# Will this change to a Trainium2 kernel pass its check?

The kernel runs 4 model parts in a row (aimv2, gmlpb, mamba370, rnnt) on the 8 cores of one Trainium2 chip. It is written with Tile and Bass and kept as a source tree under src/, which a build step joins into one file. The check builds it, runs it in the instruction-level simulator with the race detector on, and compares the outputs with a reference. The source before the change passes.

## The change

~~~diff
--- a/src/common/exchange.py
+++ b/src/common/exchange.py
@@ -1,7 +1,7 @@
 from concourse import mybir
 from concourse.replica_groups import get_cc_xor_peer_info
 CORES = [list(range(8))]
-ENGINES = 3 * 16 + 4 * 8
+ENGINES = 4 * 16 + 4 * 8
 def send(k, *moves):
     with k.tc.collective(replica_groups=CORES, shared_outs=[m[0] for m in moves], sems=len(moves)) as cc:
         for sem, (out, src, pattern) in zip(cc.sems, moves):
@@ -15,12 +15,9 @@
         for arm in k.tc.SwitchCoreId([mybir.EngineType.Pool], n=128):
             rank = arm.logical % 8
             peer = get_cc_xor_peer_info(arm.logical, rank, node_id_4=arm.node_id_4)
-            if rank == 0:
-                cc.wait_entry_barrier(synchronizes=[s[0] for s in sets])
             for sem, (buffer, parts) in zip(cc.sems, sets):
+                for place, src in parts:
+                    cc.remote_dma(place(rank), src, remote_sem=sem, pid=peer.peer_pid, routing_id=peer.peer_routing_id, dma_engine_mask=peer.peer_dma_mask)
                 if rank == 0:
                     cc.wait_inc(sem, len(parts) * ENGINES, acquire=[buffer])
-                    continue
-                for place, src in parts:
-                    cc.remote_dma(place(rank), src, remote_sem=sem, pid=peer.peer_pid, routing_id=peer.peer_routing_id, dma_engine_mask=peer.peer_dma_mask)
 
--- a/src/common/outputs.py
+++ b/src/common/outputs.py
@@ -1,5 +1,5 @@
 from src.common import exchange
-from src.common.dims import A, AB, ABC, BF16, CORES, D, SEQ, STEPS
+from src.common.dims import A, AB, ABC, BF16, CORES, D, SEQ
 def on_first(k):
     return k.tc.If(k.core == 0)
 def gather(k, *sources):
@@ -11,31 +11,21 @@
     part = lambda g, h, j: (lambda rank: g[rank, :, 128 * j:128 * j + 128], y3[32 * j:32 * j + 32, h, :])
     exchange.to_first(k, *[(g[:], [part(g, h, j) for j in range(4)]) for h, g in enumerate(out)])
     return out
-def _others(out):
-    return out.rearrange("(i c j) f -> c i (j f)", c=CORES, j=SEQ)[1:]
-def store(k, out, g, own, rows):
+def _rows(out):
+    return out.rearrange("(i c j) f -> c i (j f)", c=CORES, j=SEQ)
+def store(k, out, g, rows):
     start = k.nc.sync.dma_start
-    kinds = [(A, AB, 480, 512)] + [(AB, ABC, 512, 768)] * (rows == ABC)
     with on_first(k):
-        start(out=out[0:480, :].rearrange("(i r) f -> i r f", i=STEPS)[:, 0:SEQ, :], in_=own[0:A, :])
-        start(out=_others(out[0:480, :]), in_=g[1:, 0:A, :].rearrange("c (i j) f -> c i (j f)", j=SEQ))
-        for lo, hi, first, last in kinds:
-            place = out[first:last, :].rearrange("(c r) f -> c r f", c=CORES)
-            start(out=place[0], in_=own[lo:hi, :])
-            start(out=place[1:], in_=g[1:, lo:hi, :])
-def store_last(k, out, g, own):
+        start(out=_rows(out[0:480, :]), in_=g[:, 0:A, :].rearrange("c (i j) f -> c i (j f)", j=SEQ))
+        start(out=out[480:512, :].rearrange("(c r) f -> c r f", c=8), in_=g[:, A:AB, :])
+        if rows == ABC:
+            start(out=out[512:768, :].rearrange("(c r) f -> c r f", c=8), in_=g[:, AB:ABC, :])
+def store_last(k, out, g):
     with on_first(k):
         for n in range(2):
-            place = out[768:1280, 512 * n:512 * n + 512].rearrange("(c r) f -> c r f", c=CORES)
-            k.nc.sync.dma_start(out=place[0], in_=own[D * n:D * n + D, :])
-            k.nc.sync.dma_start(out=place[1:], in_=g[1:, D * n:D * n + D, :])
-def store_halves(k, out, halves, own):
-    start = k.nc.sync.dma_start
+            k.nc.sync.dma_start(out=out[768:1280, 512 * n:512 * n + 512].rearrange("(c r) f -> c r f", c=8), in_=g[:, D * n:D * n + D, :])
+def store_halves(k, out, halves):
     with on_first(k):
-        for h in range(2):
-            rows = out[240 * h:240 * h + 240, :].rearrange("(i r) f -> i r f", i=5)
-            for j in range(4):
-                start(out=rows[:, 0:SEQ, 128 * j:128 * j + 128], in_=own[32 * j:32 * j + 30, h, :])
         for h, g in enumerate(halves):
-            start(out=_others(out[240 * h:240 * h + 240, :]), in_=g[1:, 0:30, :].rearrange("c (i j) f -> c i (j f)", j=SEQ))
+            k.nc.sync.dma_start(out=_rows(out[240 * h:240 * h + 240, :]), in_=g[:, 0:30, :].rearrange("c (i j) f -> c i (j f)", j=SEQ))
 
--- a/src/schedule.py
+++ b/src/schedule.py
@@ -39,10 +39,10 @@
     with k.tc.issue_after(arrived.ins):
         y1, first = outputs.gather(k, ("y1_all", k["y1"][:]), ("y0_first", k["y0_0"][:]))
     rest, = outputs.gather(k, ("y0_rest", k["y0_1"][:]))
-    outputs.store(k, outs[1], y1, k["y1"], ABC)
+    outputs.store(k, outs[1], y1, ABC)
     y2, = outputs.gather(k, ("y2_all", k["y2"][:]))
-    outputs.store(k, outs[0], first, k["y0_0"], ABC)
-    outputs.store_last(k, outs[0], rest, k["y0_1"])
-    outputs.store(k, outs[2], y2, k["y2"], AB)
-    outputs.store_halves(k, outs[3], outputs.gather_halves(k, k["y3"]), k["y3"])
+    outputs.store(k, outs[0], first, ABC)
+    outputs.store_last(k, outs[0], rest)
+    outputs.store(k, outs[2], y2, AB)
+    outputs.store_halves(k, outs[3], outputs.gather_halves(k, k["y3"]))
 
~~~

## Review

The diff rewrites to_first in exchange.py: core 0 now sends to itself too, wait_entry_barrier is dropped, and the first term of ENGINES rises from 3 * 16 to 4 * 16. What do send and to_first look like in full before the change, and which semaphores and buffers do they use?

~~~text
$ cat -n src/common/exchange.py | sed -n '1,40p'
1	from concourse import mybir
2	from concourse.replica_groups import get_cc_xor_peer_info
3	CORES = [list(range(8))]
4	ENGINES = 3 * 16 + 4 * 8
5	def send(k, *moves):
6	    with k.tc.collective(replica_groups=CORES, shared_outs=[m[0] for m in moves], sems=len(moves)) as cc:
7	        for sem, (out, src, pattern) in zip(cc.sems, moves):
8	            pattern, *sizes = pattern.split(";")
9	            how = "rearrange" if "S" in pattern.split("->")[0] else "repeat"
10	            sizes = {name: int(n) for name, n in (s.split("=") for s in sizes)}
11	            count = cc.remote_dma_broadcast_einops(out, src, remote_sem=sem, sizes=sizes or None, **{how: pattern})
12	            cc.wait_inc(sem, count, acquire=[out])
13	def to_first(k, *sets):
14	    with k.tc.collective(replica_groups=CORES, shared_outs=[s[0] for s in sets], sems=len(sets), stream="outputs", alternate_barrier_sems=True) as cc:
15	        for arm in k.tc.SwitchCoreId([mybir.EngineType.Pool], n=128):
16	            rank = arm.logical % 8
17	            peer = get_cc_xor_peer_info(arm.logical, rank, node_id_4=arm.node_id_4)
18	            if rank == 0:
19	                cc.wait_entry_barrier(synchronizes=[s[0] for s in sets])
20	            for sem, (buffer, parts) in zip(cc.sems, sets):
21	                if rank == 0:
22	                    cc.wait_inc(sem, len(parts) * ENGINES, acquire=[buffer])
23	                    continue
24	                for place, src in parts:
25	                    cc.remote_dma(place(rank), src, remote_sem=sem, pid=peer.peer_pid, routing_id=peer.peer_routing_id, dma_engine_mask=peer.peer_dma_mask)
~~~

Lines 18-19 give the entry wait to rank 0 alone, and rank 0 skips the sends at line 23. Line 4 counts three peers of 16 and four of 8. Where do the libraries define wait_entry_barrier, remote_dma, wait_inc and get_cc_xor_peer_info, which decide whether a send by rank 0 brings its own entry wait and how many increments a self send gives?

~~~text
$ grep -rnE 'wait_entry_barrier|def remote_dma|def wait_inc|def get_cc_xor_peer_info|alternate_barrier_sems|entry_barrier' lib/concourse
(library or docs, not printed)
~~~

The hits in lib/concourse/tile.py show remote_dma at line 1108 taking its wait from _entry_barrier_wait_once at line 1136, with wait_entry_barrier at line 1200; the definition in replica_groups.py is at line 551. What does remote_dma emit for one transfer?

~~~text
$ cat -n lib/concourse/tile.py | sed -n '1105,1184p'
(library or docs, not printed)
~~~

How many DMA engines does the mask of a core that sends to itself hold, and does that make the new fourth term of 16 in ENGINES?

~~~text
$ cat -n lib/concourse/replica_groups.py | sed -n '545,620p'
(library or docs, not printed)
~~~

replica_groups.py lines 559-563 pair core_id with core_id ^ rank, so rank 0 addresses itself, but the bit count of that mask stands elsewhere. tile.py line 1136 gives the first remote_dma the entry wait. What does outputs.py do around the hunk: where do the buffers g lie and which source slices do the parts take?

~~~text
$ cat -n src/common/outputs.py | sed -n '1,45p'
1	from src.common import exchange
2	from src.common.dims import A, AB, ABC, BF16, CORES, D, SEQ, STEPS
3	def on_first(k):
4	    return k.tc.If(k.core == 0)
5	def gather(k, *sources):
6	    out = [k.nc.dram_tensor(name, [CORES, *t.shape], BF16) for name, t in sources]
7	    exchange.to_first(k, *[(g[:], [(lambda rank, g=g: g[rank], t)]) for g, (_, t) in zip(out, sources)])
8	    return out
9	def gather_halves(k, y3):
10	    out = [k.nc.dram_tensor(f"y3_{h}", [CORES, 32, 512], BF16) for h in range(2)]
11	    part = lambda g, h, j: (lambda rank: g[rank, :, 128 * j:128 * j + 128], y3[32 * j:32 * j + 32, h, :])
12	    exchange.to_first(k, *[(g[:], [part(g, h, j) for j in range(4)]) for h, g in enumerate(out)])
13	    return out
14	def _others(out):
15	    return out.rearrange("(i c j) f -> c i (j f)", c=CORES, j=SEQ)[1:]
16	def store(k, out, g, own, rows):
17	    start = k.nc.sync.dma_start
18	    kinds = [(A, AB, 480, 512)] + [(AB, ABC, 512, 768)] * (rows == ABC)
19	    with on_first(k):
20	        start(out=out[0:480, :].rearrange("(i r) f -> i r f", i=STEPS)[:, 0:SEQ, :], in_=own[0:A, :])
21	        start(out=_others(out[0:480, :]), in_=g[1:, 0:A, :].rearrange("c (i j) f -> c i (j f)", j=SEQ))
22	        for lo, hi, first, last in kinds:
23	            place = out[first:last, :].rearrange("(c r) f -> c r f", c=CORES)
24	            start(out=place[0], in_=own[lo:hi, :])
25	            start(out=place[1:], in_=g[1:, lo:hi, :])
26	def store_last(k, out, g, own):
27	    with on_first(k):
28	        for n in range(2):
29	            place = out[768:1280, 512 * n:512 * n + 512].rearrange("(c r) f -> c r f", c=CORES)
30	            k.nc.sync.dma_start(out=place[0], in_=own[D * n:D * n + D, :])
31	            k.nc.sync.dma_start(out=place[1:], in_=g[1:, D * n:D * n + D, :])
32	def store_halves(k, out, halves, own):
33	    start = k.nc.sync.dma_start
34	    with on_first(k):
35	        for h in range(2):
36	            rows = out[240 * h:240 * h + 240, :].rearrange("(i r) f -> i r f", i=5)
37	            for j in range(4):
38	                start(out=rows[:, 0:SEQ, 128 * j:128 * j + 128], in_=own[32 * j:32 * j + 30, h, :])
39	        for h, g in enumerate(halves):
40	            start(out=_others(out[240 * h:240 * h + 240, :]), in_=g[1:, 0:30, :].rearrange("c (i j) f -> c i (j f)", j=SEQ))
~~~

The lines of tile.py showed the entry wait of remote_dma at line 1136 and a hand-over to _sent at line 1139. The last hunk of the diff edits the stores in schedule.py. What stands before the gathers of y1, y0_0, y0_1, y2 and y3, and what runs after or around them?

~~~text
$ cat -n src/schedule.py | sed -n '1,60p'
1	from src.aimv2 import loads as aimv2_loads
2	from src.aimv2.attention import attention
3	from src.aimv2.dense import dense
4	from src.common import exchange, outputs
5	from src.common.dims import AB, ABC
6	from src.gmlpb import loads as gmlpb_loads
7	from src.gmlpb.dense_out import dense_out
8	from src.gmlpb.spatial import spatial
9	from src.mamba370 import loads as mamba_loads
10	from src.mamba370.sequence import sequence
11	from src.rnnt.last import last
12	from src.rnnt import loads as rnnt_loads
13	LOADS = [*gmlpb_loads.POSITION, *aimv2_loads.FIRST, *mamba_loads.W_IN, *aimv2_loads.DOWN[0], *gmlpb_loads.W_IN, *gmlpb_loads.W_OUT,
14	         *aimv2_loads.DOWN[1], *mamba_loads.W_OUT[0], *rnnt_loads.GATES, *mamba_loads.W_OUT[1], *rnnt_loads.DENSE]
15	SLOT = [*range(14), 1,
16	        0, 2, 3,
17	        4, 5, 6,
18	        7, 8, 9, 10, 11,
19	        12, 13, 1,
20	        0, 2,
21	        7, 8, 9, 10,
22	        11, 3,
23	        7, 8, 0, 2, 11]
24	def run(k):
25	    outs = k.outs
26	    attention(k)
27	    turn = "R e S t -> S e R t"
28	    exchange.send(k, (k["recv1a"][:], k["send1a"][:], turn), (k["recv1b"][:], k["send1b"][:], turn))
29	    dense(k)
30	    exchange.send(k, (k["recv2"][:], k["gvn"][:].rearrange("p (s f) -> p s f", s=8), "R t S f -> S t R f"))
31	    spatial(k)
32	    exchange.send(k, *[(k[f"recv3_{q}"][:], k[f"send3_{q}"][:], "R f S t -> S f R t") for q in range(2)])
33	    dense_out(k)
34	    exchange.send(k, (k["recv4"][:], k["send4"][:], "R p q l -> S p R q l"))
35	    sequence(k)
36	    exchange.send(k, *[(k[f"recv5_{f}"][:], k[f"send5_{f}"][:], "R p S l -> S p R l") for f in range(2)])
37	    last(k)
38	    arrived = k.nc.gpsimd.tensor_copy(k["ghalf"][0:1, 0:1], k["sq"][0:1, 0, 0, 0:1])
39	    with k.tc.issue_after(arrived.ins):
40	        y1, first = outputs.gather(k, ("y1_all", k["y1"][:]), ("y0_first", k["y0_0"][:]))
41	    rest, = outputs.gather(k, ("y0_rest", k["y0_1"][:]))
42	    outputs.store(k, outs[1], y1, k["y1"], ABC)
43	    y2, = outputs.gather(k, ("y2_all", k["y2"][:]))
44	    outputs.store(k, outs[0], first, k["y0_0"], ABC)
45	    outputs.store_last(k, outs[0], rest, k["y0_1"])
46	    outputs.store(k, outs[2], y2, k["y2"], AB)
47	    outputs.store_halves(k, outs[3], outputs.gather_halves(k, k["y3"]), k["y3"])
~~~

The hits in lib/concourse/tile.py also named line 1200, wait_entry_barrier, and line 1416, _entry_barrier_wait_once. Is the entry wait taken once for each collective or once for each arm?

~~~text
$ cat -n lib/concourse/tile.py | sed -n '1370,1449p'
(library or docs, not printed)
~~~

schedule.py lines 39-47 gather y1 and y0_0 together, then y0_1, y2 and the two halves of y3. outputs.py line 20 and its like read own tiles on nc.sync; with the diff these reads go. tile.py line 1416 takes the entry wait once in each basic block, so a send by rank 0 takes it. Where are y0_0, y0_1, y1 and y2 placed?

~~~text
$ grep -rnE 'y0_|"y1"|"y2"|"y3"|def tile|def section|release|tile_pool|to_first|outputs\.|ENGINES|SwitchCoreId' src
src/main.py:23:def tile_stack_aimv2_gmlpb_mamba370_rnnt_kernel(tc, ins, outs):
src/aimv2/down.py:13:    c = k.dve(k.nc.vector.tensor_tensor(k["y0_0"][:, cols], bank[0:ABC, :], k["x1_0"][:, cols], ALU.add))
src/aimv2/down.py:14:    finished(k, "y0_0", (k.dve, c))
src/aimv2/down.py:28:    finished(k, "y0_1", (k.dve, k.dve(k.nc.vector.tensor_tensor(k["y0_1"][:], bank[:], k["x1_1"][:], ALU.add))))
src/aimv2/project.py:21:        k.stream.release(f"wo{j}", pe, c)
src/aimv2/plan.py:35:    "y0_0": (W + 12352, [ABC, DIM], BF16),
src/aimv2/plan.py:36:    "y0_1": (W + 14400, [128, 512], BF16),
src/aimv2/gate_up.py:29:                        k.stream.release(name, pe, c)
src/schedule.py:40:        y1, first = outputs.gather(k, ("y1_all", k["y1"][:]), ("y0_first", k["y0_0"][:]))
src/schedule.py:41:    rest, = outputs.gather(k, ("y0_rest", k["y0_1"][:]))
src/schedule.py:42:    outputs.store(k, outs[1], y1, k["y1"], ABC)
src/schedule.py:43:    y2, = outputs.gather(k, ("y2_all", k["y2"][:]))
src/schedule.py:44:    outputs.store(k, outs[0], first, k["y0_0"], ABC)
src/schedule.py:45:    outputs.store_last(k, outs[0], rest, k["y0_1"])
src/schedule.py:46:    outputs.store(k, outs[2], y2, k["y2"], AB)
src/schedule.py:47:    outputs.store_halves(k, outs[3], outputs.gather_halves(k, k["y3"]), k["y3"])
src/common/section.py:3:def section(k, name):
src/common/outputs.py:7:    exchange.to_first(k, *[(g[:], [(lambda rank, g=g: g[rank], t)]) for g, (_, t) in zip(out, sources)])
src/common/outputs.py:12:    exchange.to_first(k, *[(g[:], [part(g, h, j) for j in range(4)]) for h, g in enumerate(out)])
src/common/stream.py:38:    def release(self, name, lane, count, last=True):
src/common/exchange.py:4:ENGINES = 3 * 16 + 4 * 8
src/common/exchange.py:13:def to_first(k, *sets):
src/common/exchange.py:15:        for arm in k.tc.SwitchCoreId([mybir.EngineType.Pool], n=128):
src/common/exchange.py:22:                    cc.wait_inc(sem, len(parts) * ENGINES, acquire=[buffer])
src/gmlpb/dense_in.py:15:    x, st, xn = k["y0_0"], k["gstats"], k["gxn"]
src/gmlpb/dense_in.py:69:        k.stream.release(f"win{j}", pe, pe.n)
src/gmlpb/plan.py:8:    "y1": (W + 15552, [ABC, DIM], BF16),
src/gmlpb/dense_out.py:10:        prod, y = k["prod"], k["y1"]
src/gmlpb/dense_out.py:24:            k.stream.release(f"wout{h}", pe, c)
src/gmlpb/dense_out.py:26:        c = dve(nc.vector.tensor_tensor(y[:], k.bank[5][0:ABC, :], k["y0_0"][:, 0:512], ALU.add))
src/gmlpb/dense_out.py:27:        finished(k, "y1", (dve, c))
src/gmlpb/position.py:12:            k.stream.release(name, k.pool, c)
src/gmlpb/position.py:16:    def tiles(self, banks):
src/mamba370/project.py:22:    def tile(self, f, engine, lane):
src/mamba370/sequence.py:55:        k.stream.release("wf", k.pe, k.pe.n)
src/mamba370/plan.py:40:    "y2": (W + 22528, [AB, DIM], BF16),
src/mamba370/own.py:8:    nc, dve, act, y, st = k.nc, k.dve, k.act, k["y1"], k["mstats"]
src/mamba370/own.py:45:                k.stream.release(f"mwo{n}{h}", pe, c)
src/mamba370/own.py:48:            c = k.dve(nc.vector.scalar_tensor_tensor(k["y2"][:, 512 * n:512 * n + 512], bank[0:AB, :], k["mstats"][0:AB, 5:6], k["y1"][0:AB, :], ALU.mult, ALU.add))
src/mamba370/own.py:49:            finished(k, "y2", (k.dve, c))
(49 lines in all)
~~~

replica_groups.py line 563 takes the mask from get_dma_mask_from_physical with both ends equal for rank 0. Where do the libraries define that function and the same-core case?

~~~text
$ grep -rnE 'def get_dma_mask_from_physical|def crosses_d2d|def dma_engine_bitmask|self_phys == peer_phys|src_phys == dst_phys|def get_dma_mask|same core|own core' lib/concourse
(library or docs, not printed)
~~~

The grep in the libraries pointed to libnrt.py line 702 for get_dma_mask_from_physical; the hits in src showed y0_0, y0_1, y1 and y2 at fixed offsets in plan.py files, with finished marking writes by k.dve. Does the mask for equal source and destination hold 16 engines, so that the self send adds the 16 which the new ENGINES counts?

~~~text
$ cat -n lib/concourse/libnrt.py | sed -n '695,745p'
(library or docs, not printed)
~~~

The hits in src showed the section definition at section.py line 3, and finished calls for y0_0 at aimv2/down.py line 14 and y1 at gmlpb/dense_out.py line 27. Own tiles are written outside a plain pool, so how does a section publish a finished write to a later reader such as the Pool send?

~~~text
$ cat -n src/common/section.py | sed -n '1,45p'
1	from contextlib import contextmanager
2	@contextmanager
3	def section(k, name):
4	    for lane in k.lanes:
5	        lane.restart()
6	    k.stream.restart()
7	    k.used, k.early, done = {}, {}, {}
8	    with k.tc.tile_critical(name=name, done=done):
9	        yield
10	        ends = [(lane, lane.n) for lane in k.lanes if lane.n and lane not in k.loose]
11	        for tensor_name, tensor in k.used.items():
12	            for lane, count in k.early.get(tensor_name, ends):
13	                done.setdefault((lane.sem, count), []).append(tensor[:])
14	        for lane in k.lanes:
15	            if lane.n:
16	                done.setdefault((lane.sem, lane.n), [])
17	    k.used = None
18	def finished(k, names, *at):
19	    for n in [names] if isinstance(names, str) else names:
20	        k.early[n] = at
21	def behind(k):
22	    t = k["scrap"]
23	    k.dve(k.nc.vector.memset(t[0:1, 0:1], 0.0))
24	    k.act(k.nc.scalar.copy(t[32:33, 0:1], k["eps"][32:33, :]))
25	    if k.pool.n:
26	        k.pool.hold(k.nc.gpsimd)
27	        k.pool(k.nc.gpsimd.memset(t[64:65, 0:1], 0.0))
~~~

The hits in lib/concourse/tile.py placed wait_inc at line 727 and wait_entry_barrier at line 1200; the lines of the class read so far did not show wait_inc. Does its acquire order the DRAM buffer for the later store also when rank 0 has itself sent into that buffer in the same arm?

~~~text
$ cat -n lib/concourse/tile.py | sed -n '727,806p'
(library or docs, not printed)
~~~

libnrt.py lines 702-709 take the mask from _dma_mask_for, whose body was not read, so the 16 of the self send is not shown directly. section.py lines 10-13 publish finished counts to later users. tile.py lines 745-746 and 759-760 show a marker that executes nothing by default and a join that pads to the largest count. Does the changed kernel pass with the self mask left open?

## Verdict

1. The change makes rank 0 send its own tiles into g[0], counts one more sender of 16, and stores from all eight parts of g, g[0] included; before, rank 0 stored its own tiles straight from nc.sync.
2. Entry wait: exchange.py lines 18-19 gave it to rank 0 without a send. tile.py lines 1136 and 1416-1429 give it to the first remote_dma in a basic block, so rank 0 keeps it.
3. Blocking: the wait_inc for set 0 now stands before the send of set 1. tile.py lines 745-746 make it a marker that executes nothing without block_collective, and it follows the own transfers of its set, as lines 766-767 demand. No cycle was found in these lines; the scheduler's order itself was not read.
4. Source reads: section.py lines 10-13 publish the finished counts; the arms of other ranks send the same tiles.
5. Read of g: acquire=[buffer] holds later reads until the full count, which now includes g[0]. Layout: outputs.py lines 7 and 11 fill g[rank], and the new rearrangements keep index 0, which goes to the rows the old own stores wrote.
6. The weightiest risk is the count. replica_groups.py lines 559-563 pair rank 0 with itself; line 576 documents 0xFFFF for the HBM peer, which is on the same SE, so 16 is likely, giving 4 * 16 + 4 * 8 = 96. The body of _dma_mask_for was not read, so this stays open. Passing is likely.

Forecast: passes.

## The check

~~~text
tile_stack_aimv2_gmlpb_mamba370_rnnt.py: 50 modules, 1967 lines
Relative error of output 0 in the simulator: 3.386e-03
Relative error of output 1 in the simulator: 5.365e-03
Relative error of output 2 in the simulator: 7.184e-03
Relative error of output 3 in the simulator: 8.459e-03
1 passed
~~~

## What the pass rests on

The changed kernel passed and the body of _dma_mask_for was left unread. What does _dma_mask_for return for equal source and destination?

~~~text
$ grep -rnE '_dma_mask_for|return 0xFFFF|0xFFFF' lib/concourse/libnrt.py
(library or docs, not printed)
~~~

The passing run printed no count, so the terms of ENGINES are still to be weighed through the detector. If the wait asked for fewer increments than arrive, either SemaphoreRace or RaceCondition could be raised. Under which conditions does the race detector's stub say that it raises each of them?

~~~text
$ grep -rnE 'SemaphoreRace|RaceCondition|semaphore race' lib/concourse
(library or docs, not printed)
~~~

The hits in libnrt.py placed _dma_mask_for at line 690 and one 0xFFFF return at line 522. Does _dma_mask_for take the full 16-engine mask when source and destination are the same core?

~~~text
$ cat -n lib/concourse/libnrt.py | sed -n '616,695p'
(library or docs, not printed)
~~~

The hits in race_detector.pyi placed SemaphoreRace at line 42 as a subclass of RaceCondition at line 41, and a condition for RaceCondition at line 141. Which rules does that stub state for waits that a part of the increments can meet?

~~~text
$ cat -n lib/concourse/race_detector.pyi | sed -n '56,135p'
(library or docs, not printed)
~~~

The same hits named line 141 of race_detector.pyi, in the docstring of prove_dma_ring_prefix, as a place that names RaceCondition.

~~~text
$ cat -n lib/concourse/race_detector.pyi | sed -n '136,215p'
(library or docs, not printed)
~~~

libnrt.py line 694 takes the mask from Rust, so the self mask stays unread there. Does a count that leaves out the new 16 make rank 0 read g before every send has landed?

The count 4 * 16 + 4 * 8 = 96 in exchange.py line 4 guards the stores of g on core 0: they wait until all eight senders, the self send included, have landed. Without the fourth 16, the wait asks for 80 while the sends likely give 96, so increments of different subsets of senders can meet it. The store on nc.sync is then not ordered behind each send into g, and the race detector on worker 1 should stop the run with a SemaphoreRace.

~~~diff
--- a/src/common/exchange.py
+++ b/src/common/exchange.py
@@ -1,7 +1,7 @@
 from concourse import mybir
 from concourse.replica_groups import get_cc_xor_peer_info
 CORES = [list(range(8))]
-ENGINES = 4 * 16 + 4 * 8
+ENGINES = 3 * 16 + 4 * 8
 def send(k, *moves):
     with k.tc.collective(replica_groups=CORES, shared_outs=[m[0] for m in moves], sems=len(moves)) as cc:
         for sem, (out, src, pattern) in zip(cc.sems, moves):
~~~

The build should pass, the simulator should run, and worker 1 should raise SemaphoreRace on a semaphore of the outputs collectives, since a wait for 80 of 96 can be met by different increments; likely no outputs are compared.

~~~text
tile_stack_aimv2_gmlpb_mamba370_rnnt.py: 50 modules, 1967 lines
E   concourse.bass_interp.WorkerRaceCondition: Worker process crashed during simulation: 1 (exit code 1)
E   Worker 1 raised bass_rust.SemaphoreRace: Pool (I-8631) waits for semaphore $135 collective_0_88 >= 96, which can be met by core 0 (I-4164) (incremented it to 32), core 4 (I-4160) (incremented it to 40), core 3 (I-4172) (incremented it to 56), core 5 (I-4162) (incremented it to 64), core 1 (I-4168) (incremented it to 80), core 2 (I-4170) (incremented it to 96) and also by core 4 (I-4160) (incremented it to 40), core 3 (I-4172) (incremented it to 56), core 5 (I-4162) (incremented it to 64), core 1 (I-4168) (incremented it to 80), core 2 (I-4170) (incremented it to 96), core 7 (I-4158) (incremented it to 104), core 6 (I-4156) (incremented it to 112): on hardware the wait may pass after either.
1 failed
~~~

## Why

In src/common/exchange.py, to_first now lets rank 0 send into its own g[0], and ENGINES rises from 80 to 96 per part. With 96 the check passed; with 80 restored and the self send kept, worker 1 raised SemaphoreRace on collective_0_88. The message says that one Pool wait can be met by two sets of increments: one with core 0, and one by the other seven cores alone, whose increments add up to 80. The last printed value, 112, lies 16 above the printed threshold of 96. The runs do not isolate the dropped wait_entry_barrier or the rewritten stores in outputs.py. In these versions a wait_inc count covering every sender into g held, with seven senders before the change and eight after it, while a count 16 short per part for eight senders failed as a semaphore race.

Read before the verdict: src/common/exchange.py:1-40, lib/concourse/tile.py:1105-1184, lib/concourse/replica_groups.py:545-620, src/common/outputs.py:1-45, src/schedule.py:1-60, lib/concourse/tile.py:1370-1449, lib/concourse/libnrt.py:695-745, src/common/section.py:1-45, lib/concourse/tile.py:727-806.
